# Will this change to a Trainium2 kernel pass its check?

The kernel runs 3 model parts in a row (lintf, moonenc, read2) on the 8 cores of one Trainium2 chip. It is written with Tile and Bass and kept as a source tree under src/, which a build step joins into one file. The check builds it, runs it in the instruction-level simulator with the race detector on, and compares the outputs with a reference. The source before the change passes.

## The change

~~~diff
--- a/src/moonenc/config.py
+++ b/src/moonenc/config.py
@@ -8,5 +8,6 @@
 ROW = 64
 PE_A, AC_A, DV_A, PO_A = 5, 5, 12, 3
 PE_B, AC_B, DV_B = 4, 1, 5
-PE_C, AC_C, DV_C, PO_C = 9, 6, 9, 1
+PE_C, AC_C, DV_C, PO_C = 9, 8, 8, 5
+SECOND = (7, 0)
 
--- a/src/moonenc/mlp.py
+++ b/src/moonenc/mlp.py
@@ -1,4 +1,4 @@
-from src.common import banks, mm, warm
+from src.common import banks, mm, norm, warm
 from src.common.names import AF, OP, P
 from src.common.stream import RING
 from src.moonenc import config as C
@@ -7,33 +7,49 @@
 def wait_load(K, name):
     n = N["m." + name]
     K.pe.wait_ge(K.ring[n % RING], 16 * (n // RING + 1))
+def in_two(K, n, *ready):
+    pool, M, T = K.pool, K.m, K.mm
+    hi, lo = M.xs[n]
+    for semaphore, count in ready:
+        pool.wait_ge(semaphore, count)
+    pool.tensor_copy(hi[:], M.x[:]).then_inc(T.poC, 1)
+    pool.wait_ge(T.poC, 2 + 2 * n)
+    pool.tensor_tensor(lo[:], M.x[:], hi[:], OP.subtract).then_inc(T.poC, 1)
+def opened(K, n):
+    K.pe.wait_ge(K.mm.poC, 3 + 2 * n)
+    return [(K.c.ident[: C.OWN, : C.OWN], x[:]) for x in K.m.xs[n]]
 def merge(K, l, meanwhile):
-    pe, dve, M, T = K.pe, K.dve, K.m, K.mm
-    pe0, dv0 = l * C.PE_C, l * C.DV_C
+    pe, act, dve, M, T = K.pe, K.act, K.dve, K.m, K.mm
+    pe0, ac0, dv0 = l * C.PE_C, l * C.AC_C, l * C.DV_C
+    acc = banks.bank(K.pairs, 1)[: C.OWN, : C.D]
+    if l == 0:
+        pe.wait_ge(K.lm.y, 1)
+    mm.chain(pe, acc, [(K.c.ident[: C.OWN, : C.OWN], M.x0)] if l == 0 else opened(K, 1), stop=False)
     pe.wait_ge(T.land_mix[l], 16)
     x = M.mixA[:].rearrange("p s e -> p (s e)").rearrange("p (c b) -> p b c", b=4)
     for n in range(2):
         out = banks.half(K.pairs, 6 * n)
         mm.turn(pe, K.c.ident, [(out[: C.KP, b * C.OWN : (b + 1) * C.OWN], x[:, 2 * n + b, :]) for b in range(2)]).then_inc(T.peC, 1)
-    for n, engine in enumerate((dve, K.act)):
+    for n, engine in enumerate((dve, act)):
         src, dst = banks.half(K.pairs, 6 * n)[: C.KP, : 2 * C.OWN], M.mT[:, 2 * n : 2 * n + 2, :].rearrange("p b t -> p (b t)")
         engine.wait_ge(T.peC, pe0 + n + 1)
         if n == 0:
             dve.tensor_copy(dst, src).then_inc(T.dvC, 1)
         else:
-            K.act.activation(dst, src, AF.Copy).then_inc(T.acC, 1)
+            act.activation(dst, src, AF.Copy).then_inc(T.acC, 1)
     wait_load(K, f"wo{l}")
-    warm.spin(pe, K.c.ident, banks.bank(K.pairs, 1), 1)
     pe.wait_ge(T.dvC, dv0 + 1)
-    pe.wait_ge(T.acC, l * C.AC_C + 1)
-    acc = banks.bank(K.pairs, 1)[: C.OWN, : C.D]
-    mm.chain(pe, acc, [(M.mT[:, b, :], M.w["o"][:, b, :]) for b in range(C.KB)]).then_inc(T.peC, 1)
+    pe.wait_ge(T.acC, ac0 + 1)
+    mm.chain(pe, acc, [(M.mT[:, b, :], M.w["o"][:, b, :]) for b in range(C.KB)], start=False).then_inc(T.peC, 1)
     dve.wait_ge(T.peC, pe0 + 3)
-    dve.tensor_tensor(M.x[:], acc, M.x0 if l == 0 else M.x[:], OP.add).then_inc(T.dvC, 1)
-    dve.wait_ge(T.dvC, dv0 + 2)
+    norm.moments(dve, M.st, acc, C.D).then_inc(T.dvC, 1)
+    act.wait_ge(T.dvC, dv0 + 2)
+    act.activation(M.x[:], acc, AF.Copy).then_inc(T.acC, 1)
     meanwhile()
-    normed.rows(K, M.x[:], T.dvC, T.poC, l * C.PO_C, dv0 + 2)
-    normed.turned(K, M.hM, C.GAIN + 2 * l + 1, 1, T.peC, T.acC, T.dvC, pe0 + 3, l * C.AC_C + 1, dv0 + 2)
+    normed.rows(K, M.x[:], T.dvC, T.poC, l * C.PO_C, dv0 + 1, (T.acC, ac0 + 2))
+    if l == 0:
+        in_two(K, 0, (T.acC, ac0 + 2))
+    normed.turned(K, M.hM, C.GAIN + 2 * l + 1, 1, T.peC, T.acC, T.dvC, pe0 + 3, ac0 + 2, dv0 + 1)
 def hidden(K, l):
     pe, act, M, T = K.pe, K.act, K.m, K.mm
     for name in (f"up{l}0", f"up{l}1", f"b_up{l}"):
@@ -45,7 +61,7 @@
         for n in range(count):
             for b in normed.ORDER:
                 if m + n == 0:
-                    normed.wait_block(K, b, T.acC, T.dvC, l * C.AC_C + 1, l * C.DV_C + 2)
+                    normed.wait_block(K, b, T.acC, T.dvC, l * C.AC_C + 2, l * C.DV_C + 1)
                 k = C.KP + (b == C.KB - 1)
                 w = M.up[:k, b, :].rearrange("p (c m) -> p m c", m=C.HB)[:, m + n, :]
                 out = acc[:, n * C.OWN : (n + 1) * C.OWN]
@@ -58,18 +74,25 @@
     act.preload_act_table(AF.Exp)
 def second(K, l):
     pe, dve, M, T = K.pe, K.dve, K.m, K.mm
-    acc = banks.bank(K.pairs, 0)[: C.OWN, : C.D]
+    acc = banks.bank(K.pairs, C.SECOND[l])[: C.OWN, : C.D]
     row = slice(C.ROW, C.ROW + 1)
     wait_load(K, "b_dn")
     mm.chain(pe, acc, [(K.c.ones[row, : C.OWN], K.c.rows[row, l * C.D : (l + 1) * C.D])], stop=False)
+    if l == 0:
+        mm.chain(pe, acc, opened(K, 0), start=False, stop=False)
     for n in range(2):
         wait_load(K, f"dn{l}{n}")
     m = 0
     for g, count in enumerate(C.UP):
-        pe.wait_ge(T.acC, l * C.AC_C + 4 + g)
+        pe.wait_ge(T.acC, l * C.AC_C + 5 + g)
         last = mm.chain(pe, acc, [(M.hid[:, m + n, :], M.dn[:, m + n, :]) for n in range(count)], start=False, stop=g == 2)
         m += count
     last.then_inc(T.peC, 1)
     dve.wait_ge(T.peC, l * C.PE_C + 9)
-    dve.tensor_tensor(M.x[:] if l == 0 else M.y[:], acc, M.x[:], OP.add).then_inc(T.dvC, 1)
+    if l:
+        dve.tensor_tensor(M.y[:], acc, M.x[:], OP.add).then_inc(T.dvC, 1)
+def kept(K):
+    K.act.wait_ge(K.mm.dvA, C.DV_A + 3)
+    K.act.activation(K.m.x[:], banks.bank(K.pairs, C.SECOND[0])[: C.OWN, : C.D], AF.Copy).then_inc(K.mm.acC, 1)
+    in_two(K, 1, (K.mm.acC, C.AC_C), (K.lm.out_b, 16 * 2))
 
--- a/src/moonenc/normed.py
+++ b/src/moonenc/normed.py
@@ -1,18 +1,16 @@
 from src.common import banks, mm, norm
 from src.common.names import AF, OP
 from src.moonenc import config as C
-def rows(K, x, dv, po, po0, dv0, meanwhile=None):
+def rows(K, x, dv, po, po0, dv0, ready):
     dve, pool, M = K.dve, K.pool, K.m
     var = M.mv[:, 1:2]
-    norm.moments(dve, M.st, x, C.D).then_inc(dv, 1)
     dve.wait_ge(dv, dv0 + 1)
     dve.bn_aggr(M.mv[:], M.st[:]).then_inc(dv, 1)
     dve.wait_ge(dv, dv0 + 2)
     dve.tensor_scalar(var, var, C.EPS, None, OP.add).then_inc(dv, 1)
     pool.wait_ge(dv, dv0 + 3)
     norm.inverse(pool, M.rstd[:], var, K.c.half[: C.OWN]).then_inc(po, 1)
-    if meanwhile:
-        meanwhile()
+    dve.wait_ge(*ready)
     dve.wait_ge(po, po0 + 1)
     norm.center(dve, M.xh[:], x, M.mv[:, 0:1], M.rstd[:]).then_inc(dv, 1)
 def centered(K, x, dv, po, dv0):
--- a/src/moonenc/plan.py
+++ b/src/moonenc/plan.py
@@ -10,6 +10,7 @@
         z = Zone(nc, "wo", "m")
         self.qkvA = z.put("qkvA", [P, 6, 156], BF, at=12288)
         self.mixA = z.put("mixA", [OWN, 8, 52], BF)
+        late = z.put("hi1", [OWN, D], BF, at=8448), z.put("lo1", [OWN, D], BF)
         z = Zone(nc, "keep", "m", span=21696)
         self.x0 = y[:, :D]
         self.x = z.put("x", [OWN, D], F32)
@@ -21,6 +22,9 @@
         self.kT = z.put("kT", [P, 768], BF)
         self.tmp = z.put("tmp", [OWN, 4, 2, 8, 16], F32)
         z.at -= 4096
+        at = z.at
+        self.xs = [(z.put("hi0", [OWN, D], BF), z.put("lo0", [OWN, D], BF)), late]
+        z.at = at
         self.pr = z.put("pr", [P, 2, 768], BF)
         self.pT = z.put("pT", [P, 2, 6, P], BF)
         self.mix = z.put("mix", [P, 6, 52], BF)
--- a/src/moonenc/program.py
+++ b/src/moonenc/program.py
@@ -21,9 +21,15 @@
         e.wait_ge(T.vec, 6)
     fill.wait_all(K, K.pe, WINDOWS[0].stop)
     for l in range(2):
-        K.dve.wait_ge(K.lm.y if l == 0 else T.dvC, 1 if l == 0 else C.DV_C)
-        normed.centered(K, M.x0 if l == 0 else M.x[:], T.dvA, T.poA, l * C.DV_A)
+        x = M.x0
+        if l == 0:
+            K.dve.wait_ge(K.lm.y, 1)
+        else:
+            x = banks.bank(K.pairs, C.SECOND[0])[: C.OWN, : C.D]
+        normed.centered(K, x, T.dvA, T.poA, l * C.DV_A)
         project.scaled(K, l)
+        if l:
+            mlp.kept(K)
         if l == 0:
             late.window(K, LC.LATE_WINDOWS[0])
             spin(4, 2)
@@ -43,6 +49,7 @@
             fill.free(K)
             fill.window(K, WINDOWS[3])
             fill.wait_all(K, K.pe, WINDOWS[3].stop)
+            K.pe.wait_ge(T.acC, C.AC_C)
         attend.run(K, l)
         if l == 0:
             late.window(K, LC.LATE_WINDOWS[2])
--- a/src/read2/config.py
+++ b/src/read2/config.py
@@ -6,7 +6,7 @@
 _WINDOWS = (
     ((5, "act"), (6, "dve"), (5, "act")),
     ((2, "act"), (3, "dve"), (2, "act")),
-    ((5, "act"), (7, "act")),
+    ((5, "act"), (6, "act")),
     ((5, "act"), (7, "act"), (6, "act"), (5, "dve"), (7, "dve"), (6, "dve")),
     ((5, "act"), (7, "act"), (6, "act"), (5, "act")),
     ((5, "act"), (7, "act"), (6, "act"), (4, "dve"), (5, "dve"), (7, "dve")),
--- a/src/read2/program.py
+++ b/src/read2/program.py
@@ -4,7 +4,7 @@
 def enter(K):
     def spin(count):
         warm.spin(K.pe, K.c.ident, banks.bank(K.pairs, 3), count)
-    K.dve.wait_ge(K.mm.dvC, 18)
+    K.dve.wait_ge(K.mm.dvC, 15)
     mlp.enter(K)
     fill.window(K, WINDOWS[5])
     spin(3)
~~~

## Review

The diff moves the residual sum of src/moonenc/mlp.py into PSUM, adds tiles hi0, lo0, hi1 and lo1 in src/moonenc/plan.py, and places kept and a new acC wait in src/moonenc/program.py. In which order do the stages of both layers run there, and which waits stand ahead of the hunks of that file?

~~~text
$ cat -n src/moonenc/program.py | sed -n '1,80p'
1	from src.common import banks, warm
2	from src.lintf import config as LC
3	from src.lintf import late
4	from src.moonenc import attend, mlp, normed, project
5	from src.moonenc import config as C
6	from src.read2 import fill
7	from src.read2.config import WINDOWS
8	def prepare(K):
9	    K.pool.memset(K.m.hM[96:, 3, :], 1.0).then_inc(K.mm.vec, 1)
10	    for n, t in enumerate((K.m.qT, K.m.kT)):
11	        K.pool.wait_ge(K.mm.vec, 3 + n)
12	        K.pool.memset(t[:], 0.0).then_inc(K.mm.vec, 1)
13	def run(K):
14	    M, T = K.m, K.mm
15	    def spin(bank, count):
16	        warm.spin(K.pe, K.c.ident, banks.bank(K.pairs, bank), count)
17	    for n, sends in (("ready", 1), ("mix", 1), ("h", 4), ("p", 4)):
18	        K.pool.wait_ge(getattr(K.lm, "out_" + n), 16 * sends)
19	    K.pool.sem_inc(T.vec, 1)
20	    for e in (K.pe, K.act, K.dve):
21	        e.wait_ge(T.vec, 6)
22	    fill.wait_all(K, K.pe, WINDOWS[0].stop)
23	    for l in range(2):
24	        K.dve.wait_ge(K.lm.y if l == 0 else T.dvC, 1 if l == 0 else C.DV_C)
25	        normed.centered(K, M.x0 if l == 0 else M.x[:], T.dvA, T.poA, l * C.DV_A)
26	        project.scaled(K, l)
27	        if l == 0:
28	            late.window(K, LC.LATE_WINDOWS[0])
29	            spin(4, 2)
30	        else:
31	            fill.window(K, WINDOWS[2])
32	            spin(4, 1)
33	        normed.turned(K, M.hT, C.GAIN + 2 * l, 0, T.peA, T.acA, T.dvA, l * C.PE_A, l * C.AC_A, l * C.DV_A, rows=3)
34	        spin(4, 2)
35	        project.sums(K, l)
36	        project.turn_by_position(K, l)
37	        if l == 0:
38	            late.window(K, LC.LATE_WINDOWS[1])
39	            spin(0, 6)
40	            late.send(K, 0)
41	            late.wait_all(K, K.pe, LC.LATE_WINDOWS[1].stop)
42	        else:
43	            fill.free(K)
44	            fill.window(K, WINDOWS[3])
45	            fill.wait_all(K, K.pe, WINDOWS[3].stop)
46	        attend.run(K, l)
47	        if l == 0:
48	            late.window(K, LC.LATE_WINDOWS[2])
49	            fill.window(K, WINDOWS[1])
50	            mlp.merge(K, l, lambda: (late.window(K, LC.LATE_WINDOWS[3]), spin(0, 5), fill.wait_all(K, K.pe, WINDOWS[1].stop)))
51	            late.send(K, 1)
52	            late.wait_all(K, K.pe, 12)
53	        else:
54	            late.total(K, 1)
55	            spin(0, 3)
56	            mlp.merge(K, l, lambda: (fill.window(K, WINDOWS[4]), spin(0, 2), K.pe.wait_ge(K.lm.y, 3)))
57	            fill.wait_all(K, K.pe, WINDOWS[4].stop)
58	        mlp.hidden(K, l)
59	        mlp.second(K, l)
~~~

The lines show that layer 1 runs normed.centered, project.scaled and fill.window with WINDOWS[2] at 24-32, then turned, sums, WINDOWS[3] at 44 and attend.run at 46. How does src/moonenc/normed.py, named in the diff, read the x it is given, and which counts on dv and po does each function use?

~~~text
$ cat -n src/moonenc/normed.py | sed -n '1,60p'
1	from src.common import banks, mm, norm
2	from src.common.names import AF, OP
3	from src.moonenc import config as C
4	def rows(K, x, dv, po, po0, dv0, meanwhile=None):
5	    dve, pool, M = K.dve, K.pool, K.m
6	    var = M.mv[:, 1:2]
7	    norm.moments(dve, M.st, x, C.D).then_inc(dv, 1)
8	    dve.wait_ge(dv, dv0 + 1)
9	    dve.bn_aggr(M.mv[:], M.st[:]).then_inc(dv, 1)
10	    dve.wait_ge(dv, dv0 + 2)
11	    dve.tensor_scalar(var, var, C.EPS, None, OP.add).then_inc(dv, 1)
12	    pool.wait_ge(dv, dv0 + 3)
13	    norm.inverse(pool, M.rstd[:], var, K.c.half[: C.OWN]).then_inc(po, 1)
14	    if meanwhile:
15	        meanwhile()
16	    dve.wait_ge(po, po0 + 1)
17	    norm.center(dve, M.xh[:], x, M.mv[:, 0:1], M.rstd[:]).then_inc(dv, 1)
18	def centered(K, x, dv, po, dv0):
19	    dve, pool, M = K.dve, K.pool, K.m
20	    mean, var = M.mv[:, 0:1], M.mv[:, 1:2]
21	    norm.moments(dve, M.st, x, C.D).then_inc(dv, 1)
22	    dve.wait_ge(dv, dv0 + 1)
23	    dve.bn_aggr(M.mv[:], M.st[:]).then_inc(dv, 1)
24	    dve.wait_ge(dv, dv0 + 2)
25	    dve.tensor_scalar(M.xh[:], x, mean, None, OP.subtract).then_inc(dv, 1)
26	    dve.tensor_scalar(var, var, C.EPS, None, OP.add).then_inc(dv, 1)
27	    pool.wait_ge(dv, dv0 + 4)
28	    norm.inverse(pool, M.rstd[:], var, K.c.half[: C.OWN]).then_inc(po, 1)
29	def turned(K, out, gain, pair, pe, ac, dv, pe0, ac0, dv0, rows=4):
30	    x = K.m.xh[:].rearrange("p (c b) -> p b c", b=4)
31	    K.pe.wait_ge(dv, dv0 + rows)
32	    for n in range(2):
33	        bank = banks.half(K.pairs, 2 * pair + n)
34	        pairs = [(bank[: C.KP, b * C.OWN : (b + 1) * C.OWN], x[:, 2 * n + b, :]) for b in range(2)]
35	        mm.turn(K.pe, K.c.ident, pairs).then_inc(pe, 1)
36	    for n, engine, mark in ((0, K.dve, dv), (1, K.act, ac)):
37	        bank = banks.half(K.pairs, 2 * pair + n)
38	        engine.wait_ge(pe, pe0 + n + 1)
39	        for b in range(2):
40	            src, dst = bank[: C.KP, b * C.OWN : (b + 1) * C.OWN], out[: C.KP, 2 * n + b, :]
41	            at = gain + 4 * (2 * n + b)
42	            g = K.c.cols[: C.KP, at : at + 1]
43	            if n == 0:
44	                K.dve.tensor_scalar(dst, src, g, None, OP.mult).then_inc(mark, 1)
45	            else:
46	                K.act.activation(dst, src, AF.Copy, scale=g).then_inc(mark, 1)
47	ORDER = (0, 2, 1, 3)
48	def wait_block(K, b, ac, dv, ac0, dv0):
49	    K.pe.wait_ge(dv if b < 2 else ac, dv0 + 5 + b if b < 2 else ac0 + b - 1)
~~~

Lines 4-46 show that rows increments dv four times and centered four times, centered reading x at 21 and 25; turned adds two on dv and two on ac. The diff sets C.DV_C to 8, while layer 0 of second no longer increments dvC. Over the whole of src, where are dvC, acC, poC, DV_C, AC_C and PO_C used?

~~~text
$ grep -rnE 'dvC|acC|poC|DV_C|AC_C|PO_C' src
src/moonenc/config.py:11:PE_C, AC_C, DV_C, PO_C = 9, 6, 9, 1
src/moonenc/mlp.py:12:    pe0, dv0 = l * C.PE_C, l * C.DV_C
src/moonenc/mlp.py:22:            dve.tensor_copy(dst, src).then_inc(T.dvC, 1)
src/moonenc/mlp.py:24:            K.act.activation(dst, src, AF.Copy).then_inc(T.acC, 1)
src/moonenc/mlp.py:27:    pe.wait_ge(T.dvC, dv0 + 1)
src/moonenc/mlp.py:28:    pe.wait_ge(T.acC, l * C.AC_C + 1)
src/moonenc/mlp.py:32:    dve.tensor_tensor(M.x[:], acc, M.x0 if l == 0 else M.x[:], OP.add).then_inc(T.dvC, 1)
src/moonenc/mlp.py:33:    dve.wait_ge(T.dvC, dv0 + 2)
src/moonenc/mlp.py:35:    normed.rows(K, M.x[:], T.dvC, T.poC, l * C.PO_C, dv0 + 2)
src/moonenc/mlp.py:36:    normed.turned(K, M.hM, C.GAIN + 2 * l + 1, 1, T.peC, T.acC, T.dvC, pe0 + 3, l * C.AC_C + 1, dv0 + 2)
src/moonenc/mlp.py:48:                    normed.wait_block(K, b, T.acC, T.dvC, l * C.AC_C + 1, l * C.DV_C + 2)
src/moonenc/mlp.py:56:        act.activation(dst, acc[:, : count * C.OWN], AF.Gelu_apprx_tanh).then_inc(T.acC, 1)
src/moonenc/mlp.py:69:        pe.wait_ge(T.acC, l * C.AC_C + 4 + g)
src/moonenc/mlp.py:74:    dve.tensor_tensor(M.x[:] if l == 0 else M.y[:], acc, M.x[:], OP.add).then_inc(T.dvC, 1)
src/moonenc/plan.py:37:NAMES = ("peA", "acA", "dvA", "poA", "peB", "acB", "dvB", "sc", "mx", "ex", "tn", "evd", "eva", "va", "peC", "acC", "dvC", "poC", "vec")
src/moonenc/program.py:24:        K.dve.wait_ge(K.lm.y if l == 0 else T.dvC, 1 if l == 0 else C.DV_C)
src/read2/plan.py:54:NAMES = ("pe", "ac", "dv", "po", "fp", "fd", "fa", "sc", "mx", "ex", "tn", "ev", "va", "tot", "acc", "peC", "acC", "dvC", "sent")
src/read2/program.py:7:    K.dve.wait_ge(K.mm.dvC, 18)
src/read2/combine.py:9:    dve.tensor_reduce(least, minus, AX.X, OP.min).then_inc(T.dvC, 1)
src/read2/combine.py:10:    act.wait_ge(T.dvC, 1)
src/read2/combine.py:11:    act.activation(R.cf[:], minus, AF.Exp, scale=-1.0, bias=least).then_inc(T.acC, 1)
src/read2/combine.py:12:    dve.wait_ge(T.acC, 1)
src/read2/combine.py:13:    dve.scalar_tensor_tensor(R.cs[:], R.cf[:], 1.0, sums, OP.mult, OP.mult, accum_out=total).then_inc(T.dvC, 1)
src/read2/combine.py:14:    dve.wait_ge(T.dvC, 2)
src/read2/combine.py:15:    dve.reciprocal(total, total).then_inc(T.dvC, 1)
src/read2/combine.py:16:    dve.wait_ge(T.dvC, 3)
src/read2/combine.py:17:    dve.tensor_scalar(R.cs[:], R.cf[:], total, None, OP.mult).then_inc(T.dvC, 1)
src/read2/combine.py:18:    dve.wait_ge(T.dvC, 4)
src/read2/combine.py:21:    dve.tensor_tensor(R.wide[:], R.cs[:].unsqueeze(2).to_broadcast(shape), one.unsqueeze(1).to_broadcast(shape), OP.mult).then_inc(T.dvC, 1)
src/read2/combine.py:22:    pe.wait_ge(T.dvC, 5)
src/read2/combine.py:26:    dve.tensor_copy(R.mixer[:], out).then_inc(T.dvC, 1)
src/read2/combine.py:29:    pe.wait_ge(T.dvC, 6)
src/read2/combine.py:37:            dve.tensor_copy(R.fin[:, at], acc).then_inc(T.dvC, 1)
src/read2/combine.py:40:            act.activation(R.fin[:, at], acc, AF.Copy).then_inc(T.acC, 1)
src/read2/combine.py:41:    pool.wait_ge(T.dvC, 7)
src/read2/combine.py:42:    pool.wait_ge(T.acC, 2)
~~~

The diff changes merge, hidden and second in src/moonenc/mlp.py, and lines of hidden stand between its hunks. Does hidden increment dvC, and what does each function before and after it add to dvC and acC?

~~~text
$ cat -n src/moonenc/mlp.py | sed -n '1,76p'
1	from src.common import banks, mm, warm
2	from src.common.names import AF, OP, P
3	from src.common.stream import RING
4	from src.moonenc import config as C
5	from src.moonenc import normed
6	from src.order import N
7	def wait_load(K, name):
8	    n = N["m." + name]
9	    K.pe.wait_ge(K.ring[n % RING], 16 * (n // RING + 1))
10	def merge(K, l, meanwhile):
11	    pe, dve, M, T = K.pe, K.dve, K.m, K.mm
12	    pe0, dv0 = l * C.PE_C, l * C.DV_C
13	    pe.wait_ge(T.land_mix[l], 16)
14	    x = M.mixA[:].rearrange("p s e -> p (s e)").rearrange("p (c b) -> p b c", b=4)
15	    for n in range(2):
16	        out = banks.half(K.pairs, 6 * n)
17	        mm.turn(pe, K.c.ident, [(out[: C.KP, b * C.OWN : (b + 1) * C.OWN], x[:, 2 * n + b, :]) for b in range(2)]).then_inc(T.peC, 1)
18	    for n, engine in enumerate((dve, K.act)):
19	        src, dst = banks.half(K.pairs, 6 * n)[: C.KP, : 2 * C.OWN], M.mT[:, 2 * n : 2 * n + 2, :].rearrange("p b t -> p (b t)")
20	        engine.wait_ge(T.peC, pe0 + n + 1)
21	        if n == 0:
22	            dve.tensor_copy(dst, src).then_inc(T.dvC, 1)
23	        else:
24	            K.act.activation(dst, src, AF.Copy).then_inc(T.acC, 1)
25	    wait_load(K, f"wo{l}")
26	    warm.spin(pe, K.c.ident, banks.bank(K.pairs, 1), 1)
27	    pe.wait_ge(T.dvC, dv0 + 1)
28	    pe.wait_ge(T.acC, l * C.AC_C + 1)
29	    acc = banks.bank(K.pairs, 1)[: C.OWN, : C.D]
30	    mm.chain(pe, acc, [(M.mT[:, b, :], M.w["o"][:, b, :]) for b in range(C.KB)]).then_inc(T.peC, 1)
31	    dve.wait_ge(T.peC, pe0 + 3)
32	    dve.tensor_tensor(M.x[:], acc, M.x0 if l == 0 else M.x[:], OP.add).then_inc(T.dvC, 1)
33	    dve.wait_ge(T.dvC, dv0 + 2)
34	    meanwhile()
35	    normed.rows(K, M.x[:], T.dvC, T.poC, l * C.PO_C, dv0 + 2)
36	    normed.turned(K, M.hM, C.GAIN + 2 * l + 1, 1, T.peC, T.acC, T.dvC, pe0 + 3, l * C.AC_C + 1, dv0 + 2)
37	def hidden(K, l):
38	    pe, act, M, T = K.pe, K.act, K.m, K.mm
39	    for name in (f"up{l}0", f"up{l}1", f"b_up{l}"):
40	        wait_load(K, name)
41	    warm.spin(pe, K.c.ident, banks.bank(K.pairs, 6), 2)
42	    m = 0
43	    for g, count in enumerate(C.UP):
44	        acc = banks.bank(K.pairs, 4 + g)
45	        for n in range(count):
46	            for b in normed.ORDER:
47	                if m + n == 0:
48	                    normed.wait_block(K, b, T.acC, T.dvC, l * C.AC_C + 1, l * C.DV_C + 2)
49	                k = C.KP + (b == C.KB - 1)
50	                w = M.up[:k, b, :].rearrange("p (c m) -> p m c", m=C.HB)[:, m + n, :]
51	                out = acc[:, n * C.OWN : (n + 1) * C.OWN]
52	                last = pe.matmul(out, w, M.hM[:k, b, :], start=b == 0, stop=b == 3, skip_group_check=True)
53	        last.then_inc(T.peC, 1)
54	        act.wait_ge(T.peC, l * C.PE_C + 6 + g)
55	        dst = M.hid[:, m : m + count, :].rearrange("p m t -> p (m t)")
56	        act.activation(dst, acc[:, : count * C.OWN], AF.Gelu_apprx_tanh).then_inc(T.acC, 1)
57	        m += count
58	    act.preload_act_table(AF.Exp)
59	def second(K, l):
60	    pe, dve, M, T = K.pe, K.dve, K.m, K.mm
61	    acc = banks.bank(K.pairs, 0)[: C.OWN, : C.D]
62	    row = slice(C.ROW, C.ROW + 1)
63	    wait_load(K, "b_dn")
64	    mm.chain(pe, acc, [(K.c.ones[row, : C.OWN], K.c.rows[row, l * C.D : (l + 1) * C.D])], stop=False)
65	    for n in range(2):
66	        wait_load(K, f"dn{l}{n}")
67	    m = 0
68	    for g, count in enumerate(C.UP):
69	        pe.wait_ge(T.acC, l * C.AC_C + 4 + g)
70	        last = mm.chain(pe, acc, [(M.hid[:, m + n, :], M.dn[:, m + n, :]) for n in range(count)], start=False, stop=g == 2)
71	        m += count
72	    last.then_inc(T.peC, 1)
73	    dve.wait_ge(T.peC, l * C.PE_C + 9)
74	    dve.tensor_tensor(M.x[:] if l == 0 else M.y[:], acc, M.x[:], OP.add).then_inc(T.dvC, 1)
~~~

hidden adds nothing to dvC. After the change layer 0 adds copy 1, moments 1, rows 3, turned 2, that is 7, against DV_C 8: a likely deadlock. Also open: bank 7 until kept, bank 1 opened early, hi0/lo0 and hi1/lo1 bytes, x0 as matmul operand, pool waits. From the diff: where does src/moonenc/plan.py place those tiles?

~~~text
$ cat -n src/moonenc/plan.py | sed -n '1,75p'
1	from src.common.arena import Zone
2	from src.common.names import BF, F32, P
3	from src.moonenc.config import D, HB, HID, KB, KP, OWN
4	class Plan:
5	    def __init__(self, nc, y):
6	        z = Zone(nc, "turnw", "m")
7	        self.w = {n: z.put("w" + n, [KP, KB, D], BF) for n in "qkvo"}
8	        self.up = z.put("up", [KP + 1, KB, HID], BF)
9	        self.dn = z.put("dn", [P, HB, D], BF)
10	        z = Zone(nc, "wo", "m")
11	        self.qkvA = z.put("qkvA", [P, 6, 156], BF, at=12288)
12	        self.mixA = z.put("mixA", [OWN, 8, 52], BF)
13	        z = Zone(nc, "keep", "m", span=21696)
14	        self.x0 = y[:, :D]
15	        self.x = z.put("x", [OWN, D], F32)
16	        self.xh = z.put("xh", [OWN, D], BF)
17	        self.hT = z.put("hT", [KP, KB, OWN], BF)
18	        self.hM = z.put("hM", [KP + 1, KB, OWN], BF)
19	        self.qkv = z.put("qkv", [OWN, 8, 3, 52], BF)
20	        self.qT = z.put("qT", [P, 768], BF)
21	        self.kT = z.put("kT", [P, 768], BF)
22	        self.tmp = z.put("tmp", [OWN, 4, 2, 8, 16], F32)
23	        z.at -= 4096
24	        self.pr = z.put("pr", [P, 2, 768], BF)
25	        self.pT = z.put("pT", [P, 2, 6, P], BF)
26	        self.mix = z.put("mix", [P, 6, 52], BF)
27	        self.mT = z.put("mT", [KP, KB, OWN], BF)
28	        self.hid = z.put("hid", [P, HB, OWN], BF)
29	        self.y = z.put("y", [OWN, D], BF)
30	        self.st = z.put("st", [OWN, 1, 6], F32)
31	        self.mv = z.put("mv", [OWN, 2], F32)
32	        self.rstd = z.put("rstd", [OWN, 1], F32)
33	        self.rq = z.put("rq", [OWN, 1], F32)
34	        self.turn = z.put("turn", [OWN, 2, 2, 16], F32)
35	        self.nm = z.put("nm", [P, 6], F32)
36	        self.rs = z.put("rs", [P, 6], F32)
37	NAMES = ("peA", "acA", "dvA", "poA", "peB", "acB", "dvB", "sc", "mx", "ex", "tn", "evd", "eva", "va", "peC", "acC", "dvC", "poC", "vec")
38	class Marks:
39	    def __init__(self, tc):
40	        for n in NAMES:
41	            setattr(self, n, tc.alloc_semaphore("m_" + n))
42	        self.land_qkv = [tc.alloc_semaphore(f"m_land_qkv{l}", fresh=True) for l in range(2)]
43	        self.land_qkv0, self.land_qkv1 = self.land_qkv
44	        self.land_v = [tc.alloc_semaphore(f"m_land_v{l}", fresh=True) for l in range(2)]
45	        self.land_mix = [tc.alloc_semaphore(f"m_land_mix{l}", fresh=True) for l in range(2)]
46	        self.land_mix0, self.land_mix1 = self.land_mix
47	        self.out_qkv0, self.out_qkv1, self.out_mix0, self.out_mix1 = (tc.alloc_semaphore(f"m_out{n}") for n in range(4))
~~~

mlp.py shows the sums of second go to bank 0 before the change, and the diff moves layer 0 to bank 7. Bank 7 must hold until kept reads it, and hi1 waits for out_b. Over the whole of src, where are bank numbers, bank and half helpers, moments, spin and out_b defined or used?

~~~text
$ grep -rnE 'banks\.(bank|half)\(|def (bank|half|pairs|moments|chain|turn|spin|inverse|center)\b|out_b' src
src/common/mm.py:1:def chain(pe, out, pairs, start=True, stop=True):
src/common/mm.py:6:def turn(pe, ident, pairs):
src/common/norm.py:2:def moments(dve, st, x, width, chunk=512):
src/common/norm.py:6:def inverse(pool, out, var, half):
src/common/norm.py:8:def center(dve, out, x, mean, rstd):
src/common/warm.py:2:def spin(pe, ident, bank, count):
src/common/banks.py:4:def bank(pairs, k):
src/common/banks.py:6:def half(pairs, k):
src/common/vectors.py:2:def turn(pe, c, psum, at, n, width, blocks):
src/moonenc/mlp.py:16:        out = banks.half(K.pairs, 6 * n)
src/moonenc/mlp.py:19:        src, dst = banks.half(K.pairs, 6 * n)[: C.KP, : 2 * C.OWN], M.mT[:, 2 * n : 2 * n + 2, :].rearrange("p b t -> p (b t)")
src/moonenc/mlp.py:26:    warm.spin(pe, K.c.ident, banks.bank(K.pairs, 1), 1)
src/moonenc/mlp.py:29:    acc = banks.bank(K.pairs, 1)[: C.OWN, : C.D]
src/moonenc/mlp.py:41:    warm.spin(pe, K.c.ident, banks.bank(K.pairs, 6), 2)
src/moonenc/mlp.py:44:        acc = banks.bank(K.pairs, 4 + g)
src/moonenc/mlp.py:61:    acc = banks.bank(K.pairs, 0)[: C.OWN, : C.D]
src/moonenc/project.py:24:        out = banks.bank(K.pairs, 2 + n)[: C.OWN, : C.D]
src/moonenc/project.py:39:    v = banks.bank(K.pairs, 4)[: C.OWN, : C.D].rearrange("p (h e) -> p h e", e=C.E)
src/moonenc/normed.py:33:        bank = banks.half(K.pairs, 2 * pair + n)
src/moonenc/normed.py:37:        bank = banks.half(K.pairs, 2 * pair + n)
src/moonenc/attend.py:8:    k0, k1, q0, q1 = (banks.half(K.pairs, n)[:52] for n in (4, 5, 7, 6))
src/moonenc/attend.py:48:    out = banks.half(K.pairs, 4 + i % 2)
src/moonenc/attend.py:52:    T, src, dst = K.mm, banks.half(K.pairs, 4 + i % 2)[:, :768], K.m.pT[:, i % 2].rearrange("p t q -> p (t q)")
src/moonenc/attend.py:68:    out = banks.bank(K.pairs, 6)[:, i * 52 : (i + 1) * 52]
src/moonenc/attend.py:76:    out = banks.bank(K.pairs, 6)[:, :312].rearrange("p (i e) -> p i e", e=52)
src/moonenc/attend.py:81:    def spin(count):
src/moonenc/attend.py:82:        warm.spin(K.pe, K.c.ident, banks.bank(K.pairs, 7), count)
src/moonenc/program.py:15:    def spin(bank, count):
src/moonenc/program.py:16:        warm.spin(K.pe, K.c.ident, banks.bank(K.pairs, bank), count)
src/read2/readout.py:7:    a, b = (banks.half(K.pairs, n) for n in (2, 3))
src/read2/readout.py:57:    out = banks.half(K.pairs, 4 + g % 2)
src/read2/mlp.py:40:    turned = [banks.half(K.pairs, n)[: C.KP, :384] for n in range(2)]
src/read2/mlp.py:51:    acc = banks.bank(K.pairs, 2)
src/read2/mlp.py:63:    out = banks.half(K.pairs, 3)[: C.KP, :256]
src/read2/mlp.py:73:        acc = banks.bank(K.pairs, 4 + n)[:, : C.HALF]
src/read2/fill.py:10:    K.pool.wait_ge(K.lm.out_b, 16 * 2)
src/read2/fill.py:23:        out = banks.half(K.pairs, C.FILL[u][0])
src/read2/fill.py:35:        src = banks.half(K.pairs, C.FILL[u][0])
src/read2/program.py:5:    def spin(count):
src/read2/program.py:6:        warm.spin(K.pe, K.c.ident, banks.bank(K.pairs, 3), count)
(74 lines in all)
~~~

plan.py puts hi0 and lo0 where pr starts (line 24), over tmp, and hi1 at byte 8448 of zone wo, below qkvA at 12288. The grep points to src/read2/fill.py:10, which also waits for out_b 32. What does free release there, and what orders the bank 7 writes of WINDOWS[3] after earlier readers?

~~~text
$ cat -n src/read2/fill.py | sed -n '1,62p'
1	from src.common import banks, gaps, mm
2	from src.common.names import AF, P
3	from src.common.stream import RING
4	from src.read2 import config as C
5	from src.order import N
6	def wait_all(K, engine, units):
7	    engine.wait_ge(K.rm.fd, gaps.count(C.FILL, units, "dve"))
8	    engine.wait_ge(K.rm.fa, gaps.count(C.FILL, units, "act"))
9	def free(K):
10	    K.pool.wait_ge(K.lm.out_b, 16 * 2)
11	    K.pool.sem_inc(K.mm.vec, 1)
12	    for e in (K.act, K.dve):
13	        e.wait_ge(K.mm.vec, 7)
14	def turns(K, units):
15	    pe, R = K.pe, K.r
16	    for u in units:
17	        g, b = C.UNITS[u]
18	        for w in gaps.before(C.FILL, u):
19	            by = C.FILL[w][1]
20	            pe.wait_ge(K.rm.fd if by == "dve" else K.rm.fa, gaps.count(C.FILL, w + 1, by))
21	        load = N[f"r.tab{g}"]
22	        pe.wait_ge(K.ring[load % RING], 16 * (load // RING + 1))
23	        out = banks.half(K.pairs, C.FILL[u][0])
24	        if b < 4:
25	            pairs = [(out[:, t * P : (t + 1) * P], R.tab[:, g * C.TILES + t, b * P : (b + 1) * P]) for t in range(C.TILES)]
26	        else:
27	            pairs = [(out[64 * (t // 4) : 64 * (t // 4) + 64, (t % 4) * P : (t % 4 + 1) * P], R.tab[:, g * C.TILES + t, 512:]) for t in range(C.TILES)]
28	        mm.turn(pe, K.c.ident, pairs).then_inc(K.rm.fp, 1)
29	def out(K, units, engine):
30	    R = K.r
31	    for u in units:
32	        if C.FILL[u][1] != engine:
33	            continue
34	        g, b = C.UNITS[u]
35	        src = banks.half(K.pairs, C.FILL[u][0])
36	        dst, src = (R.tabT[:, C.SLOT[g], b, :], src) if b < 4 else (R.tab4[:, g, :], src[:, :512])
37	        if engine == "dve":
38	            K.dve.wait_ge(K.rm.fp, u + 1)
39	            K.dve.tensor_copy(dst, src).then_inc(K.rm.fd, 1)
40	        else:
41	            K.act.wait_ge(K.rm.fp, u + 1)
42	            K.act.activation(dst, src, AF.Copy).then_inc(K.rm.fa, 1)
43	def window(K, units):
44	    turns(K, units)
45	    out(K, units, "act")
46	    out(K, units, "dve")
~~~

fill.py:10-13 holds act and dve on vec 7, after out_b 32, before WINDOWS[3] evicts; lines 18-20 wait through gaps.before, and 36 picks R.tabT or R.tab4 as the target of the copies at 39 and 42. If tabT reaches bytes 8448 on of zone wo before merge of layer 1 reads hi1, data is lost. Over the whole of src, where do Zone and put place tabT, tab4 and other neighbours of wo?

~~~text
$ grep -rnE 'Zone\(|tabT = |tab4 = |tabT"|tab4"|"wo"|at=[0-9]{4,}|class Zone|SPANS?|FROM =|span=' src
src/common/arena.py:9:      ("wo", 16384), ("mlp", 16384), ("qkv", 8192), ("x", 12288), ("norm", 12288), ("hid", 6144), ("keep", 28256)])
src/common/arena.py:11:class Zone:
src/common/arena.py:12:    def __init__(self, nc, zone, layer, span=None):
src/common/consts.py:6:        z = Zone(nc, "const", "c")
src/order.py:14:    ("mm", "land_qkv1", 16), ("mm", "out_qkv1", 32), "m.dn10", "m.dn11", "r.g_m", "r.g_out", "r.tab4",
src/moonenc/plan.py:6:        z = Zone(nc, "turnw", "m")
src/moonenc/plan.py:10:        z = Zone(nc, "wo", "m")
src/moonenc/plan.py:11:        self.qkvA = z.put("qkvA", [P, 6, 156], BF, at=12288)
src/moonenc/plan.py:13:        z = Zone(nc, "keep", "m", span=21696)
src/read2/plan.py:7:        z = Zone(nc, "read", "r")
src/read2/plan.py:17:        self.tab = Zone(nc, "table", "r").put("tab", [P, GROUPS * TILES, D], BF)
src/read2/plan.py:19:        self.tabT = Zone(nc, "mlp", "r", span=span).put("tabT", [P, GROUPS, 4, 1024], BF)
src/read2/plan.py:20:        z = Zone(nc, "wo", "r")
src/read2/plan.py:21:        self.tab4 = z.put("tab4", [P, GROUPS, 512], BF)
src/read2/plan.py:25:        z = Zone(nc, "turnw", "r")
src/lintf/plan.py:6:            return Zone(nc, name, "l")
src/lintf/plan.py:12:        self.wo = zone("wo").put("wo", [P, 8, 1024], BF)
src/lintf/plan.py:19:        self.part = zone("wo").put("part", [P, 6, 1024], BF)
src/lintf/plan.py:24:        self.xh2 = z.put("xh2", [96, 1024], BF, at=3072)
~~~

The grep shows tab4 at the start of zone wo (src/read2/plan.py:20-21), tabT in zone mlp (19), and part of src/lintf/plan.py:19 also in wo, 12288 bytes by 6 x 1024 x 2 if BF is two bytes wide. Which tiles of src/read2/plan.py follow tab4 in wo, and could they reach 8448 while hi1 and lo1 live?

~~~text
$ cat -n src/read2/plan.py | sed -n '1,40p'
1	from src.common.arena import ZONES, Zone
2	from src.common.names import BF, F32, P
3	from src.read2.config import D, GROUPS, HID, KB, KP, OWN, TILES
4	class Plan:
5	    READOUT = ("stA", "pkA", "finA", "h2T", "pr", "pT", "o", "pack", "raw", "nm", "al", "gs", "stat", "cf", "cs", "small", "wide", "mixer", "fin")
6	    def __init__(self, nc, y):
7	        z = Zone(nc, "read", "r")
8	        self.gu = z.put("gu", [KP, KB, 2 * HID], BF)
9	        self.wd = z.put("wd", [KP, 2, D], BF)
10	        self.gain = z.put("gain", [OWN, 2, D], BF)
11	        self.h1A = z.put("h1A", [P, D], BF)
12	        self.ptA = z.put("ptA", [P, D], BF)
13	        self.h2A = z.put("h2A", [P, D], BF)
14	        self.rsA = z.put("rsA", [P, 2], F32)
15	        self.rmsA = z.put("rmsA", [P, 1], F32)
16	        self.stA = z.put("stA", [OWN, 8, 2], F32)
17	        self.tab = Zone(nc, "table", "r").put("tab", [P, GROUPS * TILES, D], BF)
18	        span = sum(ZONES[n][1] for n in ("mlp", "qkv", "x", "norm"))
19	        self.tabT = Zone(nc, "mlp", "r", span=span).put("tabT", [P, GROUPS, 4, 1024], BF)
20	        z = Zone(nc, "wo", "r")
21	        self.tab4 = z.put("tab4", [P, GROUPS, 512], BF)
22	        self.pkA = z.put("pkA", [P, D], BF)
23	        self.finA = z.put("finA", [P, D], BF)
24	        self.y = y[:OWN]
25	        z = Zone(nc, "turnw", "r")
26	        self.h1 = z.put("h1", [OWN, D], BF)
27	        self.hT = z.put("hT", [KP, KB, P], BF)
28	        self.th = z.put("th", [P, HID], F32)
29	        self.hid = z.put("hid", [P, HID], BF)
30	        self.hidT = z.put("hidT", [KP, 2, P], BF)
31	        self.part = z.put("part", [P, D], BF)
32	        self.h2 = z.put("h2", [OWN, D], BF)
33	        self.h2T = z.put("h2T", [P, 5, P], BF)
34	        self.pr = z.put("pr", [P, 2, 1024], BF)
35	        self.pT = z.put("pT", [P, 2, TILES, P], BF)
36	        self.o = z.put("o", [P, 2, D // 2], F32)
37	        self.pack = z.put("pack", [P, D], BF)
38	        self.st = z.put("st", [OWN, 2, 6], F32)
39	        self.mv = z.put("mv", [OWN, 2], F32)
40	        self.ms = z.put("ms", [OWN, 1], F32)
~~~

In wo, pkA and finA follow tab4 (src/read2/plan.py:21-23); whether they end at or before 8448 needs D and GROUPS, which src/read2/plan.py:3 imports from src/read2/config.py without showing them. What are D, GROUPS and the bank list FILL there, and which unit of WINDOWS[3] reaches bank 7 first after the change?

~~~text
$ cat -n src/read2/config.py | sed -n '1,40p'
1	D, WIDE, EXTRA, HID, OWN, EPS = 576, 416, 160, 192, 16, 1e-6
2	KB, KP = 6, 96
3	GROUPS, TILES = 6, 8
4	HALF = 288
5	SLOT = (1, 2, 3, 0, 4, 5)
6	_WINDOWS = (
7	    ((5, "act"), (6, "dve"), (5, "act")),
8	    ((2, "act"), (3, "dve"), (2, "act")),
9	    ((5, "act"), (7, "act")),
10	    ((5, "act"), (7, "act"), (6, "act"), (5, "dve"), (7, "dve"), (6, "dve")),
11	    ((5, "act"), (7, "act"), (6, "act"), (5, "act")),
12	    ((5, "act"), (7, "act"), (6, "act"), (4, "dve"), (5, "dve"), (7, "dve")),
13	    ((6, "act"), (7, "dve"), (6, "act")),
14	    ((6, "act"), (7, "act"), (4, "dve")),
15	)
16	_BLOCKS = [(g, b) for g in range(6) for b in range(4)]
17	UNITS = _BLOCKS[:12] + [(0, 4), (1, 4), (2, 4)] + _BLOCKS[12:16] + [(3, 4)] + _BLOCKS[16:20] + [(4, 4)] + _BLOCKS[20:] + [(5, 4)]
18	FILL = sum(_WINDOWS, ())
19	_ENDS = [sum(map(len, _WINDOWS[: n + 1])) for n in range(len(_WINDOWS))]
20	WINDOWS = [range(end - len(w), end) for w, end in zip(_WINDOWS, _ENDS)]
~~~

tab4 takes 6 x 512 x 2 = 6144 bytes, pkA and finA 576 x 2 = 1152 each, ending at 8448 if alignment adds nothing and BF is two bytes. WINDOWS[3] writes bank 5, then bank 7 (line 10). Diff hunk puts kept after project.scaled: which engines, banks and tmp, pr or qkvA tiles does src/moonenc/project.py use there and after?

~~~text
$ cat -n src/moonenc/project.py | sed -n '1,62p'
1	from src.common import banks, exchange
2	from src.common.names import AF, OP
3	from src.common.stream import RING
4	from src.moonenc import config as C
5	from src.moonenc import normed
6	from src.order import N
7	def tables(K):
8	    pool, c, M = K.pool, K.c, K.mm
9	    for n in ("cos", "sin"):
10	        pool.wait_ge(K.ring[N["m." + n] % RING], 16 * (N["m." + n] // RING + 1))
11	    pool.tensor_scalar(c.turn[:, 0], c.turn_raw[:], C.SCALE, None, OP.mult).then_inc(M.vec, 1)
12	    pool.tensor_copy(c.turn[:, 1], c.turn_raw[:]).then_inc(M.vec, 1)
13	def scaled(K, l):
14	    pool, M, po, base = K.pool, K.m, K.mm.poA, l * C.PO_A
15	    pool.wait_ge(po, base + 1)
16	    pool.wait_ge(K.mm.vec, 2)
17	    pool.tensor_scalar(M.turn[:], K.c.turn[:], M.rstd[:], None, OP.mult).then_inc(po, 1)
18	    pool.tensor_scalar(M.rq[:], M.rstd[:], C.SCALE, None, OP.mult).then_inc(po, 1)
19	def sums(K, l):
20	    pe, M, T = K.pe, K.m, K.mm
21	    for n, name in enumerate("qkv"):
22	        load = N[f"m.w{name}{l}"]
23	        pe.wait_ge(K.ring[load % RING], 16 * (load // RING + 1))
24	        out = banks.bank(K.pairs, 2 + n)[: C.OWN, : C.D]
25	        for b in normed.ORDER:
26	            if n == 0:
27	                normed.wait_block(K, b, T.acA, T.dvA, l * C.AC_A, l * C.DV_A)
28	            last = pe.matmul(out, M.hT[:, b, :], M.w[name][:, b, :], start=b == 0, stop=b == 3)
29	        last.then_inc(T.peA, 1)
30	def turn_by_position(K, l):
31	    act, dve, pool, M, T = K.act, K.dve, K.pool, K.m, K.mm
32	    pe0, ac0, dv0 = l * C.PE_A, l * C.AC_A, l * C.DV_A
33	    qk = K.pairs[1][: C.OWN, :, : C.D].rearrange("p t (h e) -> p t h e", e=C.E)
34	    for e in (act, dve):
35	        e.wait_ge(T.poA, (l + 1) * C.PO_A)
36	    for n, factor in enumerate((M.rq, M.rstd)):
37	        act.wait_ge(T.peA, pe0 + 3 + n)
38	        act.activation(M.qkv[:, :, n, 32:], qk[:, n, :, 32:], AF.Copy, scale=factor[:]).then_inc(T.acA, 1)
39	    v = banks.bank(K.pairs, 4)[: C.OWN, : C.D].rearrange("p (h e) -> p h e", e=C.E)
40	    act.wait_ge(T.peA, pe0 + 5)
41	    act.activation(M.qkv[:, :, 2, :], v, AF.Copy, scale=M.rstd[:]).then_inc(T.acA, 1)
42	    out = getattr(T, f"out_qkv{l}")
43	    pool.wait_ge(T.acA, ac0 + 5)
44	    exchange.scatter(pool, M.qkvA[:, :, 104:], M.qkv[:, :, 2, :], T.land_v[l], out, "R (i r) S c -> S (R r) i c", r=16)
45	    src = qk[:, :, :, :32].rearrange("p t h (m two) -> p two t h m", two=2)
46	    dst = M.qkv[:, :, 0:2, :32].rearrange("p h t (m two) -> p two t h m", two=2)
47	    cos, sin = (M.turn[:, :, n, :].unsqueeze(2).to_broadcast([C.OWN, 2, 8, 16]) for n in range(2))
48	    dve.wait_ge(T.acA, ac0 + 4)
49	    for n, (part, table) in enumerate(((0, cos), (1, sin), (1, cos), (0, sin))):
50	        dve.tensor_tensor(M.tmp[:, n], src[:, part], table, OP.mult).then_inc(T.dvA, 1)
51	    for n, op in enumerate((OP.subtract, OP.add)):
52	        dve.wait_ge(T.dvA, dv0 + 8 + 2 * n)
53	        dve.tensor_tensor(dst[:, n], M.tmp[:, 2 * n], M.tmp[:, 2 * n + 1], op).then_inc(T.dvA, 1)
54	    pool.wait_ge(T.dvA, dv0 + 12)
55	    src = M.qkv[:, :, 0:2, :].rearrange("p h t e -> p h (t e)")
56	    exchange.scatter(pool, M.qkvA[:, :, :104], src, T.land_qkv[l], out, "R (i r) S c -> S (R r) i c", r=16)
~~~

In layer 1 project.py writes tmp on dve at 50, behind the dve wait on peC at the end of second of layer 0, so PE has read hi0 and lo0; kept precedes turned's act copies, on which sums waits at 27. The dvC count remains decisive. In src/common, what do moments, center, chain and gaps.before return, and does any helper add a hidden increment?

~~~text
$ grep -rnE 'bn_stats|norm\.|def (moments|inverse|center|chain|turn|before|count|spin)\b|return |then_inc\(dv|then_inc.*dvC|getattr\(' src/common
src/common/mm.py:1:def chain(pe, out, pairs, start=True, stop=True):
src/common/mm.py:5:    return last
src/common/mm.py:6:def turn(pe, ident, pairs):
src/common/mm.py:10:    return last
src/common/norm.py:2:def moments(dve, st, x, width, chunk=512):
src/common/norm.py:4:        last = dve.bn_stats(st[:, n, :], x[:, at : min(at + chunk, width)])
src/common/norm.py:5:    return last
src/common/norm.py:6:def inverse(pool, out, var, half):
src/common/norm.py:7:    return pool.tensor_tensor(out, var, half, OP.pow)
src/common/norm.py:8:def center(dve, out, x, mean, rstd):
src/common/norm.py:9:    return dve.tensor_scalar(out, x, mean, rstd, OP.subtract, OP.mult)
src/common/norm.py:11:    return dve.scalar_tensor_tensor(out, mean, -1.0, rstd, OP.mult, OP.mult)
src/common/norm.py:13:    return act.activation(out, x, AF.Identity, bias=nmr, scale=rstd)
src/common/warm.py:2:def spin(pe, ident, bank, count):
src/common/arena.py:24:        return self.nc.alloc_sbuf_tensor_at(f"{self.layer}_{name}", list(shape), dtype, offset=self.start + at)
src/common/banks.py:3:    return [nc.alloc_psum_tensor(f"pair{k}", [P, 2, 512], F32) for k in range(4)]
src/common/banks.py:5:    return pairs[k // 2][:, k % 2, :]
src/common/banks.py:7:    return pairs[k // 2][:, k % 2, :].bitcast(BF)
src/common/stream.py:3:    return [tc.alloc_semaphore(f"load{k}") for k in range(RING)]
src/common/stream.py:8:            queue.wait_ge(getattr(getattr(K, marks), semaphore), count)
src/common/vectors.py:2:def turn(pe, c, psum, at, n, width, blocks):
src/common/vectors.py:8:    return last
src/common/vectors.py:12:    return act.activation(cols.rearrange("p (j v) -> p j v", v=n), src, AF.Copy)
src/common/exchange.py:2:    return pool.remote_dma_broadcast_einops(dst, src, remote_sem=recv, local_sem=local, rearrange=pattern, sizes=sizes or None)
src/common/exchange.py:4:    return pool.remote_dma_broadcast_einops(dst, src, remote_sem=recv, local_sem=local, repeat=pattern, sizes=sizes or None)
src/common/exchange.py:6:    return pool.remote_sem_update_broadcast(recv, local)
src/common/softmax.py:3:    return dve.tensor_reduce(out, scores, AX.XY, OP.max, negate=True)
src/common/softmax.py:5:    return act.activation(out, scores, AF.Exp, bias=minus, scale=scale, accum_out=total)
src/common/gaps.py:1:def count(table, units, engine):
src/common/gaps.py:2:    return sum(e == engine for _, e in table[:units])
src/common/gaps.py:3:def before(table, u):
src/common/gaps.py:4:    return [w for w in range(u) if table[w][0] == table[u][0]][-1:]
~~~

The returns in src/common show one instruction behind each then_inc, with no added increment in moments, center or chain, so dvC gets 7 in layer 0. gaps.before gives the last unit on the same bank. The x0 operand type, bank 1 against late windows and the out_b senders stay unread. Does the check stop at the layer 1 wait on dvC?

## Verdict

1. The change keeps the residual in PSUM, sets DV_C to 8 and drops the layer 0 dvC increment of second.
2. Before, each layer gave copy 1, add 1, rows 4 (moments included), turned 2, second 1 = 9 (mlp.py:22, 32, 74; normed.py:7-17, 44), equal to DV_C.
3. Now layer 0 gives copy 1, moments 1, rows 3, turned 2 = 7. The grep for dvC over src shows no other moonenc increment, and read2/plan.py:54 is another set. The new wait of 15 in read2/program.py fits 7 + 8.
4. In layer 1, dv0 is 8. The copy raises dvC to 8, but PE waits for 9 (mlp.py:27). The next increment, moments, stands on DVE behind peC pe0+3, which only PE's blocked chain gives. Neither moves: a deadlock.
5. Bank 7: WINDOWS[3] first waits for the bank 5 copy of WINDOWS[2] (gaps.py:4, fill.py:18-20), which act queues behind kept; closed.
6. hi0 and lo0 lie over tmp; in layer 1 DVE writes tmp (project.py:50) after its layer 0 peC wait at mlp.py:73, and the layer 0 write comes before merge; closed against that writer.
7. hi1 starts at 8448, where finA likely ends: 6144 + 1152 + 1152 (read2/plan.py:21-23, read2/config.py:1-3).
8. Open: x0 as a matmul operand, bank 1 against late windows, the out_b senders. They weigh less than step 4.

Forecast: deadlock.

## The check

~~~text
tile_stack_lintf_moonenc_read2.py: 41 modules, 1814 lines
E   concourse.bass_interp.DeadlockException: Deadlock detected!
Core 6 deadlocked waiting for Sem178 (m_dvC), sem=8 is_ge 12 in I-2266
Core 6 deadlocked waiting for Sem178 (m_dvC), sem=8 is_ge 9 in I-2201
Core 6 deadlocked waiting for Sem176 (m_peC), sem=11 is_ge 12 in I-2207
Core 6 deadlocked waiting for Sem178 (m_dvC), sem=8 is_ge 10 in I-2209
Core 6 deadlocked waiting for Sem220 (r_land_y0), sem=0 is_ge 16 in I-2636
(cores stuck: [0, 1, 2, 3, 4, 5, 6, 7]; every core's waits and its program are in check.log)
1 failed
~~~

## Finding the cause

The run stopped with m_dvC at 8 while waits ask for 9, 10 and 12, and m_peC at 11 where 12 is awaited. That agrees with a base of 8 for layer 1 over a true total of 7. How does src/moonenc/config.py now spell the line with DV_C?

~~~text
$ cat -n src/moonenc/config.py | sed -n '1,14p'
1	D, HEADS, E, TILES, OWN, EPS = 416, 8, 52, 6, 96, 1e-5
2	KB, KP, HB = 4, 104, 13
3	HID = 1664
4	SCALE = 0.138675049
5	UP = (5, 5, 3)
6	ON_ACT = (1, 4)
7	GAIN, VEC = 32, 32
8	ROW = 64
9	PE_A, AC_A, DV_A, PO_A = 5, 5, 12, 3
10	PE_B, AC_B, DV_B = 4, 1, 5
11	PE_C, AC_C, DV_C, PO_C = 9, 8, 8, 5
12	SECOND = (7, 0)
~~~

config.py line 11 sets DV_C to 8, and the increments that layer 0 makes on dvC add up to 7. The edit changes that number alone and leaves the residual in PSUM, the new tiles and the order as they are. Does the kernel pass once layer 1 counts from 7?

The message names m_dvC at 8 with waits for 9, 10 and 12, and m_peC at 11 with a wait for 12. In the changed kernel layer 0 increments dvC 7 times: copy 1, moments 1, rows 3, turned 2; second adds one in layer 1 alone. src/moonenc/config.py line 11 sets DV_C to 8, so merge takes dv0 = 8 in layer 1. Its tensor_copy raises dvC from 7 to 8, while PE waits for dv0 + 1 = 9 before the chain that raises peC to 12. DVE waits for peC pe0 + 3 = 9 + 3 = 12 before moments, the next increment of dvC. Each waits on the other. The DV_C value of 8 set it off; the wait of 15 in src/read2/program.py fits 7 + 8.

~~~diff
--- a/src/moonenc/config.py
+++ b/src/moonenc/config.py
@@ -8,6 +8,6 @@
 ROW = 64
 PE_A, AC_A, DV_A, PO_A = 5, 5, 12, 3
 PE_B, AC_B, DV_B = 4, 1, 5
-PE_C, AC_C, DV_C, PO_C = 9, 8, 8, 5
+PE_C, AC_C, DV_C, PO_C = 9, 8, 7, 5
 SECOND = (7, 0)
 
~~~

With DV_C at 7 the copy of layer 1 raises dvC to 8 and meets the wait of PE, the last increment of second reaches 15, and read2 enters. The check likely passes; the parts not read, bank 1 against late windows and x0 as operand, leave a small risk.

~~~text
tile_stack_lintf_moonenc_read2.py: 41 modules, 1814 lines
Relative error of output 0 in the simulator: 3.095e-03
Relative error of output 1 in the simulator: 3.558e-03
Relative error of output 2 in the simulator: 9.160e-03
1 passed
~~~

## Why

In src/moonenc/config.py the change set DV_C to 8, while layer 0 incremented dvC 7 times: copy 1, moments 1, rows 3, turned 2. In merge of layer 1 the copy raised dvC from 7 to 8, but PE waited for dv0 + 1 = 9 before the chain that raises peC to 12. DVE waited for that 12 before moments, the next increment of dvC, so neither could go on. The run stopped with m_dvC at 8 against a wait for 9 and m_peC at 11 against a wait for 12. Changing only DV_C to 7 made the check pass, which isolates the number. In the source before the change (9) and in the version that passed (7), DV_C equalled the dvC increments of layer 0; in the failing version it was one more.

Read before the verdict: src/moonenc/program.py:1-80, src/moonenc/normed.py:1-60, src/moonenc/mlp.py:1-76, src/moonenc/plan.py:1-75, src/read2/fill.py:1-62, src/read2/plan.py:1-40, src/read2/config.py:1-40, src/moonenc/project.py:1-62.
